# Will this change to a Trainium2 kernel pass its check?

The kernel runs 3 model parts in a row (ditl, mixerb, mamba370) on the 8 cores of one Trainium2 chip. It is written with Tile and Bass and kept as a source tree under src/, which a build step joins into one file. The check builds it, runs it in the instruction-level simulator with the race detector on, and compares the outputs with a reference. The source before the change passes.

## The change

~~~diff
--- a/src/common/exchange.py
+++ b/src/common/exchange.py
@@ -1,6 +1,6 @@
 BUFFER = {
     "mod_a": "mod_all_a", "mod_b": "mod_all_b",
-    "mix_b": "mix_all_b", "mix_a": "mix_all_a",
+    "att_b_0": "part_all_b_0", "att_b_1": "part_all_b_1", "att_a_0": "part_all_a_0", "att_a_1": "part_all_a_1",
     "h2_b": "h2_all_b", "root_b": "root_all_b", "h2_a": "h2_all_a", "root_a": "root_all_a",
     "part_b_0": "part_all_b_0", "part_b_1": "part_all_b_1", "part_a_0": "part_all_a_0", "part_a_1": "part_all_a_1",
     "y0_b": "y0_all_b", "y0_rest": "y0_rest_b", "y0_a": "y0_all_a",
@@ -28,9 +28,9 @@
     def scatter(self, name, mine):
         dims = " ".join("abcd"[: len(mine.shape) - 2])
         self._send(name, mine, rearrange=f"R p S {dims} -> S p R {dims}")
-    def scatter_parts(self, name):
+    def scatter_parts(self, name, mine=None):
         for half in ("_0", "_1"):
-            self.scatter(name + half, self.prog.sb(name + half))
+            self.scatter(name + half, self.prog.sb((mine or name) + half))
     def let_pass(self, buffer):
         nc = self.prog.nc
         nc.gpsimd.keepalive_nop([nc.gpsimd.lower_ap(self.prog.sb(buffer)[:])])
--- a/src/common/memory_map.py
+++ b/src/common/memory_map.py
@@ -59,7 +59,8 @@
 _put("w_q", [128, 8, 128], BF16, "boot", "qkv")
 _put("w_k", [128, 8, 128], BF16, "boot", "qkv")
 _put("w_v", [128, 8, 128], BF16, "boot", "qkv")
-_put("w_o", [128, 8, 1024], BF16, "boot", "proj")
+_put("w_o", [128, 1024], BF16, "boot", "attn")
+_at["next"] += 14_336
 _put("w_up", [128, 8, 512], BF16, "boot", "ffn")
 for _n in "01":
     _put("w_dn_" + _n, [128, 2, 1024], BF16, "boot", "sum0")
@@ -99,7 +100,7 @@
 for _h in "ba":
     _put("hid_" + _h, [128, 4, 256], BF16, "ffn", "sum0", at=_x - 8192 if _h == "b" else None)
     for _n in "01":
-        _put(f"part_{_h}_{_n}", [128, 8, 4, 32], BF16, "ffn", "sum1")
+        _put(f"part_{_h}_{_n}", [128, 8, 4, 32], BF16, "attn", "sum1")
 _put("rows_t", [1, 4, 768], BF16, "proj", "sum0", at=WORK)
 _put("w_up2", [128, 8, 512], BF16, "proj", "ffn", at=BUFFERS["hT"][0])
 _put("pre", [128, 4, 256], F32, "ffn", "ffn", at=BUFFERS["w_q"][0])
@@ -148,7 +149,6 @@
 _put("mod_all_a", [128, 8, 16], F32, "boot", "end", at=164_864)
 _put("mod_all_b", [128, 8, 32], F32, "boot", "end")
 for _h in "ba":
-    _put("mix_all_" + _h, [128, 8, 32], BF16, "boot", "end")
     _put("h2_all_" + _h, [128, 8, 8, 32], BF16, "boot", "sum1")
     for _n in "01":
         _put(f"part_all_{_h}_{_n}", [128, 8, 4, 32], BF16, "boot", "sum1")
--- a/src/common/mlp.py
+++ b/src/common/mlp.py
@@ -20,7 +20,7 @@
         made.append(act.up(nc.scalar.activation(hid[:, m, :], pre[:, m, :], ACTF.Gelu_apprx_tanh, bias=bias[:, m : m + 1])))
     return made
 def down_parts(prog, sec, w, hid, parts, made, groups, free=(), midway=None):
-    nc, pe, act, dve = prog.nc, prog.pe, prog.act, prog.dve
+    nc, pe, act, dve, copied = prog.nc, prog.pe, prog.act, prog.dve, {}
     last = hid.shape[1] - 1
     for m in range(last + 1):
         pe.after(made[m] if made else None)
@@ -41,10 +41,12 @@
             lane.after(ready)
             m_copy = lane.up(nc.vector.tensor_copy(dst, src) if lane is dve else nc.scalar.copy(dst, src))
             sec.free(m_copy, part)
+            copied[bank] = m_copy
             sec.hold(lane, prog.banks.pair(bank // 2))
             if midway and i == len(groups) // 2 - 1:
                 midway()
     sec.hold(pe, hid)
+    return copied
 def rows_of(w):
     return [w[:, m, :] for m in range(w.shape[1])]
 def add_up(prog, sec, out, parts, begun=False):
--- a/src/ditl/attention.py
+++ b/src/ditl/attention.py
@@ -1,5 +1,6 @@
 from concourse import mybir
 from src.common import idle
+from src.common.mlp import down_parts
 from src.ditl import mod, own, qkv
 from src.ditl.config import HALF, ROW_AT
 ALU, ACTF, BF16 = mybir.AluOpType, mybir.ActivationFunctionType, mybir.dt.bfloat16
@@ -7,6 +8,7 @@
 UNITS = [(qt, head) for half in (1, 0) for head in (0, 1) for qt in (2 * half, 2 * half + 1)]
 S_BANKS, ST_BANKS, O_BANKS = (0, 1, 2), (3, 4, 5), (6, 7)
 TURN_AT = 512
+PARTS = ((4, (0, 1)), (3, (2, 3)), (0, (4, 5)), (5, (6, 7)))
 def attend(prog):
     sb, pe, act, dve = prog.sb, prog.pe, prog.act, prog.dve
     with prog.section("attention") as sec:
@@ -29,6 +31,7 @@
         a.scale("b")
         a.exped[2] = mod.rest(prog, sec, a.exped[2])
         a.turn("b")
+        a.project("b")
         a.scores(5, 6, 7)
         a.rows(2)
         idle.keep_warm(prog, sec, ST_BANKS[0], 1)
@@ -40,8 +43,9 @@
         a.values(3)
         a.scale("a")
         a.turn("a")
+        a.project("a")
         queries = [a.queries(g) for g in range(4)]
-        sec.hold(pe, *queries, *prog.both("kz"), sb("val"), sb("ident"), sb("neg_max"), *prog.both("probT"), sb("mixed"))
+        sec.hold(pe, *queries, *prog.both("kz"), sb("val"), sb("ident"), sb("neg_max"), *prog.both("probT"), sb("mixed"), sb("w_o"))
         sec.hold(act, *queries, *prog.both("probT"), *prog.banks.pairs)
         sec.hold(dve, sb("stat2"), sb("neg_max"), sb("val"), sb("mixed"), sb("qz_a1"), *prog.banks.pairs)
 class Attention:
@@ -109,5 +113,10 @@
             inst = nc.tensor.transpose(out[:, i, :], sb("mixed")[:, i, :], sb("ident")[:])
         dve.after(pe.up(inst))
         self.sent = dve.up(nc.vector.tensor_copy(dest[:].rearrange("p (b r) t -> p b (r t)", b=2), out))
-        self.sec.free(self.sent, dest)
+    def project(self, half):
+        sb, sec = self.prog.sb, self.sec
+        mix = sb("mixT_" + half)[:].rearrange("p r t -> p (r t)").unsqueeze(1)
+        copied = down_parts(self.prog, sec, [sb("w_o")[:]], mix, self.prog.both("part_" + half), [self.sent], PARTS, free=(None, None, None, self.exped[2]))
+        self.max[3] = copied[0]
+        self.exped[1], self.exped[2], self.exped[3] = (copied[b] for b in (4, 5, 3))
 
--- a/src/ditl/loads.py
+++ b/src/ditl/loads.py
@@ -21,8 +21,8 @@
     mod, w = sb("w_mod_b"), ins["ditl_w_mod"]
     parts = [(mod[:, i : i + 1024], w[:, 2048 + i : 3072 + i]) for i in range(0, 4096, 1024)]
     down = ins["ditl_w_down"]
-    mats = [matrix(sb(n), ins["ditl_" + n][:, :], run=1024) for n in ("w_o", "w_up")]
-    return [(mod, parts)] + mats + [matrix(sb(f"w_dn_{i}"), down[256 * i : 256 * i + 256, :]) for i in range(2)]
+    out = [(mod, parts), (sb("w_o"), [(sb("w_o")[:], ins["ditl_w_o"][:, :])]), matrix(sb("w_up"), ins["ditl_w_up"][:, :], run=1024)]
+    return out + [matrix(sb(f"w_dn_{i}"), down[256 * i : 256 * i + 256, :], run=1024) for i in range(2)]
 def sliced(prog):
     sb, ins, pid = prog.sb, prog.ins, prog.rank["pool"]
     own = [(sb("xo")[32 * i : 32 * i + 32, :], ins["ditl_x"][bass.ds(pid * 32 + 256 * i, 32), :]) for i in range(2)]
@@ -31,5 +31,5 @@
     cores = ("core_a", "core_b", "hbm")
     out = {"ditl_" + n: (None, cores) for n in ("cond", "w_q", "w_k", "w_v", "w_up")}
     out |= {"ditl_" + n: (cores,) for n in ("b_q", "b_k", "b_v", "b_up")}
-    return out | {"ditl_w_mod": (cores, None), "ditl_w_down": (cores, None)}
+    return out | {"ditl_" + n: (cores, None) for n in ("w_mod", "w_o", "w_down")}
 
--- a/src/ditl/plan.py
+++ b/src/ditl/plan.py
@@ -12,7 +12,7 @@
     attention.attend(prog)
     prog.exchange.gather("mod_b", prog.sb("mod_mine_b"))
     for half in "ba":
-        prog.exchange.scatter("mix_" + half, prog.sb("mixT_" + half))
+        prog.exchange.scatter_parts("att_" + half, "part_" + half)
     mod.add_rest(prog)
     own.biases(prog)
 def project(prog):
--- a/src/ditl/proj.py
+++ b/src/ditl/proj.py
@@ -1,6 +1,7 @@
 from concourse import mybir
 from src.common import idle
 from src.common.elementwise import along
+from src.common.mlp import add_up
 from src.common.own_norm import center, deviation, squares
 from src.ditl import fold
 from src.ditl.config import EPS, FT, GATE1, OWN
@@ -15,7 +16,7 @@
         idle.keep_warm(prog, sec, WARM_BANK, 2)
         squares(prog, sec, sb("h2_b")[:], center(prog, sec, sb("h2_b"), sb("x1h_b"), SUM_BANK, rounded))
         complete(prog, sec, "b")
-        sec.hold(pe, sb("w_o"), sb("mix_all_b"), sb("b_o_row"), sb("ones_row"))
+        sec.hold(pe, sb("b_o_row"), sb("ones_row"))
         sec.hold(dve, sb("mod"), sb("xoT"))
 def second(prog):
     sb, pe, dve = prog.sb, prog.pe, prog.dve
@@ -31,24 +32,14 @@
         idle.keep_warm(prog, sec, WARM_BANK, 2)
         deviation(prog, sec, sb("root_a"), range(FT), EPS, SQUARE_BANK, squared, rooted)
         idle.keep_warm(prog, sec, WARM_BANK, 7)
-        sec.hold(pe, sb("w_o"), sb("mix_all_a"), sb("b_o_row"), sb("ones_row"))
+        sec.hold(pe, sb("b_o_row"), sb("ones_row"))
         sec.hold(dve, sb("mod"), sb("xoT"))
 def attend_out(prog, sec, half):
-    nc, pe, w, mix = prog.nc, prog.pe, prog.sb("w_o"), prog.sb("mix_all_" + half)
-    bias, ones = prog.sb("b_o_row"), prog.sb("ones_row")[0:1, 0:OWN]
+    nc, bias, ones = prog.nc, prog.sb("b_o_row"), prog.sb("ones_row")[0:1, 0:OWN]
+    outs = [prog.banks.f32(b)[:, 0 : 4 * OWN] for b in BANKS[half]]
     for i in range(FT):
-        out = prog.banks.f32(BANKS[half][i // 4])[:, i % 4 * OWN : (i % 4 + 1) * OWN]
-        nc.tensor.matmul(out, bias[:, i * 128 : (i + 1) * 128], ones, start=i % 4 == 0, stop=False, skip_group_check=True)
-    done = []
-    for b in range(2):
-        out = prog.banks.f32(BANKS[half][b])
-        for ft in range(4):
-            for s in range(FT):
-                f = (4 * b + ft) * 128
-                inst = nc.tensor.matmul(out[:, ft * OWN : (ft + 1) * OWN], w[:, s, f : f + 128], mix[:, s, :],
-                                        start=False, stop=s == FT - 1, skip_group_check=True)
-        done.append(pe.up(inst))
-    return done
+        nc.tensor.matmul(outs[i // 4][:, i % 4 * OWN : (i % 4 + 1) * OWN], bias[:, i * 128 : (i + 1) * 128], ones, start=i % 4 == 0, stop=False, skip_group_check=True)
+    return [add_up(prog, sec, out, [part], begun=True) for out, part in zip(outs, prog.both("part_all_" + half))]
 def own_of(half):
     return slice(OWN, 2 * OWN) if half == "b" else slice(0, OWN)
 def residual(prog, sec, half, done):
~~~

## Review

Nothing has been read yet. The change moves the output projection into attention and reuses the part buffers for a second exchange. Which files lie in src/, and so where can the memory map, exchange and plan be read?

~~~text
$ wc -l src/*
     1 src/NAME
   206 src/build.py
    27 src/common/arena.py
    14 src/common/banks.py
    44 src/common/consts.py
     4 src/common/elementwise.py
    40 src/common/exchange.py
     7 src/common/idle.py
    39 src/common/lanes.py
    13 src/common/loading.py
   168 src/common/memory_map.py
    61 src/common/mlp.py
    24 src/common/norms.py
    34 src/common/own_norm.py
    28 src/common/program.py
    21 src/common/store.py
    28 src/common/stream.py
   112 src/ditl/attention.py
     9 src/ditl/config.py
    34 src/ditl/ffn.py
    25 src/ditl/finish.py
    28 src/ditl/fold.py
    34 src/ditl/loads.py
    59 src/ditl/mod.py
    38 src/ditl/norm1.py
    24 src/ditl/own.py
    33 src/ditl/plan.py
    67 src/ditl/proj.py
    79 src/ditl/qkv.py
     8 src/main.py
    15 src/mamba370/config.py
    19 src/mamba370/conv.py
    53 src/mamba370/decay.py
    31 src/mamba370/loads.py
    51 src/mamba370/mixing.py
    20 src/mamba370/norm.py
    54 src/mamba370/out.py
    62 src/mamba370/plan.py
    33 src/mamba370/proj.py
    38 src/mamba370/setup.py
    43 src/mixerb/channel_mix.py
    51 src/mixerb/channel_norm.py
    13 src/mixerb/config.py
    33 src/mixerb/fold.py
    14 src/mixerb/gains.py
    28 src/mixerb/loads.py
    11 src/mixerb/plan.py
    37 src/mixerb/sums.py
    51 src/mixerb/token_mix.py
    30 src/mixerb/token_norm.py
    86 src/schedule.py
  2082 total
~~~

The list shows that the memory map, exchange, banks, arena and lanes lie in src/common and the attention code in src/ditl. Where does the memory map place w_o, part_*, mixT_*, hid_* and the receive buffers, and which buffers lie beside them?

~~~text
$ cat -n src/common/memory_map.py | sed -n '1,80p'
1	from concourse import mybir
2	ORDER = (
3	    "boot", "mod", "norm1", "qkv", "attn", "proj", "ffn", "fin",
4	    "tok0", "chan0", "sum0", "tok1", "chan1", "sum1",
5	    "min", "mixing", "mout", "msum", "end",
6	)
7	PHASE = {name: i for i, name in enumerate(ORDER)}
8	F32, BF16 = mybir.dt.float32, mybir.dt.bfloat16
9	SLAB = 212_000
10	BUFFERS = {}
11	_at = {"next": 0}
12	def _put(name, shape, dtype, born, dies, at=None):
13	    size = 4 if dtype == F32 else 2
14	    for d in shape[1:]:
15	        size *= d
16	    off = _at["next"] if at is None else at
17	    BUFFERS[name] = (off, shape, dtype, PHASE[born], PHASE[dies])
18	    _at["next"] = off + size + -size % 32
19	    return _at["next"]
20	_put("ident", [128, 128], BF16, "boot", "end", at=0)
21	_put("zeros", [128, 512], BF16, "boot", "end")
22	_put("steps", [128, 256], BF16, "boot", "end")
23	_put("mask", [128, 128], BF16, "boot", "end")
24	_put("ones", [128, 128], BF16, "boot", "end")
25	_put("td_own", [128, 2, 3, 32], BF16, "boot", "sum1")
26	_put("b_td_own", [1, 2, 32], BF16, "boot", "sum1")
27	_put("b_v", [1, 128], BF16, "boot", "qkv")
28	_put("one", [1, 1], F32, "boot", "end")
29	_put("rms_mine", [128, 32], F32, "sum1", "min")
30	_put("rate", [128, 4], F32, "sum1", "mixing")
31	_put("ones_row", [1, 512], BF16, "boot", "end")
32	_put("vec_a", [14, 128], BF16, "boot", "attn")
33	_put("vec_m", [48, 128], BF16, "boot", "mod")
34	_put("vec_b", [74, 128], BF16, "boot", "attn")
35	_put("col_a", [128, 14], F32, "boot", "end")
36	_put("col_m", [128, 48], F32, "boot", "qkv")
37	_put("col_b", [128, 74], F32, "boot", "end")
38	_put("eps", [128, 2], F32, "boot", "end")
39	_put("power", [128, 2], F32, "boot", "end")
40	_put("heads", [128, 12], BF16, "boot", "end")
41	_put("cond_in", [1, 128], BF16, "boot", "mod")
42	_put("cond", [128, 1], BF16, "mod", "mod")
43	_put("mod_mine_a", [128, 16], F32, "mod", "mod")
44	_put("mod_mine_b", [128, 32], F32, "mod", "mod")
45	_put("mod", [128, 48], F32, "norm1", "end")
46	_put("stat1", [128, 4, 20], F32, "norm1", "norm1")
47	_put("gated", [128, 8], F32, "norm1", "end")
48	_put("shift2", [128, 8], BF16, "proj", "proj")
49	_put("b_up", [128, 4], F32, "proj", "ffn")
50	_put("cen", [128, 8, 32], F32, "proj", "end")
51	_put("sq", [128, 8, 32], BF16, "proj", "end")
52	_put("root_b", [128, 32], F32, "proj", "end")
53	_put("root_a", [128, 32], F32, "proj", "end")
54	_put("stat2", [128, 4], F32, "attn", "attn")
55	_put("neg_max", [128, 8], BF16, "attn", "attn")
56	_put("b_q8", [128, 1], F32, "qkv", "qkv")
57	_put("w_mod_a", [128, 2048], BF16, "boot", "mod", at=11_776)
58	_put("w_mod_b", [128, 4096], BF16, "boot", "mod")
59	_put("w_q", [128, 8, 128], BF16, "boot", "qkv")
60	_put("w_k", [128, 8, 128], BF16, "boot", "qkv")
61	_put("w_v", [128, 8, 128], BF16, "boot", "qkv")
62	_put("w_o", [128, 8, 1024], BF16, "boot", "proj")
63	_put("w_up", [128, 8, 512], BF16, "boot", "ffn")
64	for _n in "01":
65	    _put("w_dn_" + _n, [128, 2, 1024], BF16, "boot", "sum0")
66	for _i in range(2):
67	    _put(f"g_t{_i}", [128, 768], BF16, "boot", "sum1")
68	    _put(f"b_t{_i}", [128, 768], BF16, "boot", "sum1")
69	    _put(f"tu{_i}", [128, 2, 384], BF16, "boot", "sum1")
70	    _put(f"td{_i}", [128, 3, 256], BF16, "boot", "sum1")
71	    _put(f"cu{_i}", [128, 6, 384], BF16, "boot", "sum1")
72	    _put(f"cd{_i}", [128, 3, 768], BF16, "boot", "sum1")
73	_put("w_in", [128, 8, 772], BF16, "boot", "min")
74	_put("w_om", [128, 2, 1024], BF16, "boot", "mout")
75	for _i in range(4):
76	    _x = _put(f"x{_i}", [128, 1024], BF16, "boot", "norm1", at=110_208 if _i == 0 else None)
77	_put("xh", [128, 4, 1024], BF16, "norm1", "norm1")
78	_put("hT", [128, 8, 512], BF16, "norm1", "qkv")
79	WORK = BUFFERS["hT"][0] + 8192
80	for _n in ("b0", "b1", "a0", "a1"):
~~~

The list named the memory map at 168 lines, and its first part is read beside this one. What do lines 81 to 160 say on the part_* and receive buffers?

~~~text
$ cat -n src/common/memory_map.py | sed -n '81,160p'
81	    _put("qz_" + _n, [128, 256], BF16, "boot", "attn")
82	for _n in "01":
83	    _put("kz_" + _n, [128, 512], BF16, "boot", "attn")
84	_put("val", [128, 4, 2, 66], BF16, "boot", "attn")
85	for _i in range(2):
86	    _put(f"probT_{_i}", [128, 4, 256], BF16, "attn", "attn")
87	_put("mixed", [128, 2, 128], BF16, "attn", "attn")
88	_at["next"] = WORK + 11_776
89	_put("xo", [64, 1024], BF16, "boot", "norm1")
90	_put("xoT", [128, 8, 64], F32, "norm1", "proj")
91	for _h in "ba":
92	    _put("mixT_" + _h, [128, 8, 32], BF16, "attn", "proj")
93	    _put("x1_" + _h, [128, 8, 32], F32, "proj", "sum1")
94	    _put("x1h_" + _h, [128, 8, 32], BF16, "proj", "proj")
95	    _put("h2_" + _h, [128, 8, 32], BF16, "proj", "ffn")
96	    _put("y0_" + _h, [128, 8, 32], BF16, "fin", "min")
97	_put("diag", [128, 18, 128], BF16, "boot", "mixing")
98	_put("ub", [128, 4, 260], BF16, "boot", "min")
99	for _h in "ba":
100	    _put("hid_" + _h, [128, 4, 256], BF16, "ffn", "sum0", at=_x - 8192 if _h == "b" else None)
101	    for _n in "01":
102	        _put(f"part_{_h}_{_n}", [128, 8, 4, 32], BF16, "ffn", "sum1")
103	_put("rows_t", [1, 4, 768], BF16, "proj", "sum0", at=WORK)
104	_put("w_up2", [128, 8, 512], BF16, "proj", "ffn", at=BUFFERS["hT"][0])
105	_put("pre", [128, 4, 256], F32, "ffn", "ffn", at=BUFFERS["w_q"][0])
106	_put("y0_rows_b", [128, 2, 1024], BF16, "fin", "tok1", at=BUFFERS["hT"][0])
107	_put("y0_rows_a", [128, 2, 1024], BF16, "fin", "end")
108	_put("ht", [128, 2, 768], BF16, "tok0", "tok1", at=BUFFERS["w_mod_a"][0])
109	_put("u", [128, 3, 768], BF16, "tok0", "sum1")
110	_put("tu_root", [128, 2, 384], BF16, "tok0", "tok1")
111	_put("x1b", [128, 6, 2, 132], BF16, "chan0", "chan1")
112	_put("hidm", [128, 3, 256], BF16, "chan0", "chan1")
113	_put("pre_m", [128, 3, 256], F32, "chan0", "chan1")
114	_put("mean_diag", [128, 2, 128], BF16, "chan0", "chan1")
115	_put("junk", [128, 2, 128], BF16, "chan0", "chan1")
116	_put("wsum", [128, 384], BF16, "fin", "chan1")
117	_put("stat4", [128, 6], F32, "chan0", "chan1")
118	_put("root16", [128, 2], BF16, "chan0", "chan1")
119	_put("b_ch", [128, 3], F32, "fin", "chan1")
120	_put("b_c16", [128, 6], BF16, "fin", "chan1")
121	_at["next"] = WORK + 6144
122	for _i in range(2):
123	    for _n, _f in (("0", 4), ("1", 2)):
124	        _put(f"partm{_i}_{_n}", [128, 8, _f, 32], BF16, f"chan{_i}", f"sum{_i}")
125	_put("x2_own", [128, 6, 32], BF16, "sum0", "sum1")
126	_put("y1", [128, 6, 32], BF16, "sum1", "end")
127	_put("y1_rows", [128, 2, 768], BF16, "min", "end", at=WORK + 3072)
128	_put("stat3", [128, 2, 20], F32, "tok0", "chan1", at=BUFFERS["stat1"][0])
129	_put("uc", [128, 4, 256], BF16, "min", "mixing", at=BUFFERS["w_o"][0])
130	_put("gu", [128, 2, 256], F32, "min", "min")
131	_put("sg", [128, 2, 256], BF16, "min", "mixing")
132	for _n in ("dt_pre", "dt_low", "dt", "neg_run"):
133	    _put(_n, [128, 2, 4], F32, "min", "mixing")
134	_put("a", [128, 2, 4], BF16, "min", "mixing")
135	_put("fade", [128, 4, 384], BF16, "min", "mixing")
136	_put("lf", [128, 4, 384], BF16, "mixing", "mixing")
137	_put("vdt", [128, 2, 256], BF16, "mixing", "mixing")
138	for _n in ("m2", "sqm"):
139	    _put(_n, [128, 2, 256], BF16, "mixing", "mout")
140	for _n, _f in (("0", 5), ("1", 4)):
141	    _put(f"partu_{_n}", [128, 8, _f, 32], BF16, "mout", "msum")
142	_put("rst2", [128, 32], F32, "msum", "msum")
143	_put("tmp2", [128, 8, 32], F32, "msum", "msum")
144	for _n in "01":
145	    _put("y2_" + _n, [128, 4, 32], BF16, "msum", "end")
146	for _n in "01":
147	    _put("y2_row_" + _n, [32, 512], BF16, "msum", "end")
148	_put("mod_all_a", [128, 8, 16], F32, "boot", "end", at=164_864)
149	_put("mod_all_b", [128, 8, 32], F32, "boot", "end")
150	for _h in "ba":
151	    _put("mix_all_" + _h, [128, 8, 32], BF16, "boot", "end")
152	    _put("h2_all_" + _h, [128, 8, 8, 32], BF16, "boot", "sum1")
153	    for _n in "01":
154	        _put(f"part_all_{_h}_{_n}", [128, 8, 4, 32], BF16, "boot", "sum1")
155	_put("y0_all_a", [128, 8, 8, 32], BF16, "boot", "end")
156	_put("y0_all_b", [128, 8, 6, 32], BF16, "boot", "end")
157	_put("y0_rest_b", [128, 8, 2, 32], BF16, "boot", "end")
158	_put("rms_all", [128, 8, 32], F32, "boot", "end")
159	for _n, _f, _g in (("0", 4, 5), ("1", 2, 4)):
160	    _put("partm_all_" + _n, [128, 8, _f, 32], BF16, "boot", "end")
~~~

The list named exchange.py with 40 lines. How does a send pick its buffer and its semaphore, and does anything assume that each buffer is sent to once?

~~~text
$ cat -n src/common/exchange.py | sed -n '1,40p'
1	BUFFER = {
2	    "mod_a": "mod_all_a", "mod_b": "mod_all_b",
3	    "mix_b": "mix_all_b", "mix_a": "mix_all_a",
4	    "h2_b": "h2_all_b", "root_b": "root_all_b", "h2_a": "h2_all_a", "root_a": "root_all_a",
5	    "part_b_0": "part_all_b_0", "part_b_1": "part_all_b_1", "part_a_0": "part_all_a_0", "part_a_1": "part_all_a_1",
6	    "y0_b": "y0_all_b", "y0_rest": "y0_rest_b", "y0_a": "y0_all_a",
7	    "partm0_0": "partm_all_0", "partm0_1": "partm_all_1", "x2": "x2_all",
8	    "partm1_0": "partm_all_0", "partm1_1": "partm_all_1", "y1": "y1_all",
9	    "rms": "rms_all", "partu_0": "partu_all_0", "partu_1": "partu_all_1",
10	    "y2_0": "y2_all_0", "y2_1": "y2_all_1",
11	}
12	class Exchange:
13	    def __init__(self, prog):
14	        self.prog = prog
15	        self.slot = {name: i for i, name in enumerate(BUFFER)}
16	    def open(self):
17	        outs = [self.prog.sb(name)[:] for name in dict.fromkeys(BUFFER.values())]
18	        return self.prog.tc.collective(replica_groups=[list(range(8))], sems=len(BUFFER), shared_outs=outs)
19	    def attach(self, handle):
20	        self.handle = handle
21	    def _send(self, name, mine, **pattern):
22	        sem, every = self.handle.sems[self.slot[name]], self.prog.sb(BUFFER[name])
23	        inc = self.handle.remote_dma_broadcast_einops(every[:], mine[:], remote_sem=sem, **pattern)
24	        self.handle.wait_inc(sem, inc, acquire=[every[:]])
25	    def gather(self, name, mine):
26	        dims = " ".join("abcd"[: len(mine.shape) - 1])
27	        self._send(name, mine, repeat=f"R p {dims} -> S p R {dims}")
28	    def scatter(self, name, mine):
29	        dims = " ".join("abcd"[: len(mine.shape) - 2])
30	        self._send(name, mine, rearrange=f"R p S {dims} -> S p R {dims}")
31	    def scatter_parts(self, name):
32	        for half in ("_0", "_1"):
33	            self.scatter(name + half, self.prog.sb(name + half))
34	    def let_pass(self, buffer):
35	        nc = self.prog.nc
36	        nc.gpsimd.keepalive_nop([nc.gpsimd.lower_ap(self.prog.sb(buffer)[:])])
37	    def settle(self, queue, loaded):
38	        engine = {"sp": self.prog.nc.sync}[queue]
39	        names = [name for name in dict.fromkeys(BUFFER.values()) if not name.startswith("y2")] + loaded
40	        engine.keepalive_nop([engine.lower_ap(self.prog.sb(name)[:]) for name in names])
~~~

The list named attention.py with 112 lines. Which banks, lanes and order does the attention use, and what do max, exped and sent mean for the new project step?

~~~text
$ cat -n src/ditl/attention.py | sed -n '1,80p'
1	from concourse import mybir
2	from src.common import idle
3	from src.ditl import mod, own, qkv
4	from src.ditl.config import HALF, ROW_AT
5	ALU, ACTF, BF16 = mybir.AluOpType, mybir.ActivationFunctionType, mybir.dt.bfloat16
6	X = mybir.AxisListType.X
7	UNITS = [(qt, head) for half in (1, 0) for head in (0, 1) for qt in (2 * half, 2 * half + 1)]
8	S_BANKS, ST_BANKS, O_BANKS = (0, 1, 2), (3, 4, 5), (6, 7)
9	TURN_AT = 512
10	def attend(prog):
11	    sb, pe, act, dve = prog.sb, prog.pe, prog.act, prog.dve
12	    with prog.section("attention") as sec:
13	        a = Attention(prog, sec)
14	        a.scores(0, 1, 2)
15	        v = [qkv.values(prog, sec, 0)]
16	        a.scores(3)
17	        a.rows(0)
18	        v.append(qkv.values(prog, sec, 1))
19	        a.exponentials(0)
20	        a.rows(1)
21	        v.append(qkv.values(prog, sec, 2))
22	        qkv.copy_values(prog, 0, v[1])
23	        a.exponentials(1)
24	        v.append(qkv.values(prog, sec, 3))
25	        a.ready = qkv.copy_values(prog, 1, v[3])
26	        a.scores(4)
27	        a.values(0)
28	        a.values(1)
29	        a.scale("b")
30	        a.exped[2] = mod.rest(prog, sec, a.exped[2])
31	        a.turn("b")
32	        a.scores(5, 6, 7)
33	        a.rows(2)
34	        idle.keep_warm(prog, sec, ST_BANKS[0], 1)
35	        a.exponentials(2)
36	        a.rows(3, dve)
37	        a.exponentials(3)
38	        own.turn(prog, sec, a.filled[3])
39	        a.values(2)
40	        a.values(3)
41	        a.scale("a")
42	        a.turn("a")
43	        queries = [a.queries(g) for g in range(4)]
44	        sec.hold(pe, *queries, *prog.both("kz"), sb("val"), sb("ident"), sb("neg_max"), *prog.both("probT"), sb("mixed"))
45	        sec.hold(act, *queries, *prog.both("probT"), *prog.banks.pairs)
46	        sec.hold(dve, sb("stat2"), sb("neg_max"), sb("val"), sb("mixed"), sb("qz_a1"), *prog.banks.pairs)
47	class Attention:
48	    def __init__(self, prog, sec):
49	        self.prog, self.sec = prog, sec
50	        self.max, self.filled, self.exped, self.valued = {}, {}, {}, {}
51	        self.tiles = 0
52	    def queries(self, group):
53	        return self.prog.sb(f"qz_{'ba'[group // 2]}{group % 2}")
54	    def scores(self, *units):
55	        prog, nc, sb, pe, dve = self.prog, self.prog.nc, self.prog.sb, self.prog.pe, self.prog.dve
56	        for u in units:
57	            (qt, head), out = UNITS[u], prog.banks.f32(S_BANKS[u % 3])
58	            pe.after(self.max.get(u - 3), self.filled.get((u - 3) // 2))
59	            m = pe.up(nc.tensor.matmul(out, self.queries(u // 2)[:, qt % 2 * 128 : (qt % 2 + 1) * 128], sb(f"kz_{head}")[:], start=True, stop=True))
60	            dve.after(m)
61	            self.max[u] = dve.up(nc.vector.tensor_reduce(sb("neg_max")[:, u : u + 1], out, X, ALU.max, negate=True))
62	    def rows(self, group, lane=None):
63	        prog, nc, sb, pe, lane = self.prog, self.prog.nc, self.prog.sb, self.prog.pe, lane or self.prog.act
64	        at, bank = ROW_AT[group % 2], prog.banks.f32(S_BANKS[(2 * group + 1) % 3])
65	        pe.after(self.max[2 * group + 1])
66	        for i in range(2):
67	            u = 2 * group + i
68	            inst = nc.tensor.matmul(bank[at : at + 1, i * 128 : (i + 1) * 128], sb("neg_max")[:, u : u + 1], sb("ident")[:], start=True, stop=True)
69	        lane.after(pe.up(inst))
70	        dst, src = self.queries(group)[at : at + 1, :], bank[at : at + 1, 0:HALF]
71	        self.filled[group] = lane.up(nc.scalar.copy(dst, src) if lane is prog.act else nc.vector.tensor_copy(dst, src))
72	    def exponentials(self, group):
73	        prog, nc, sb, pe, act, head = self.prog, self.prog.nc, self.prog.sb, self.prog.pe, self.prog.act, group % 2
74	        prob = sb(f"probT_{head}")
75	        pe.after(self.filled[group])
76	        for pair in range(2):
77	            n = self.tiles
78	            self.tiles += 1
79	            out = prog.banks.f32(ST_BANKS[n % 3])
80	            pe.after(self.exped.get(n - 3))
~~~

Placement was shown: part_b_* follows hid_b over x1 and x2, part_a_* follows hid_a onto xh, and the gap left after the smaller w_o keeps w_up at its offset. A second send to each part_all buffer uses its own semaphore slot. What does the rest of attention.py show on exped, valued and sent?

~~~text
$ cat -n src/ditl/attention.py | sed -n '80,112p'
80	            pe.after(self.exped.get(n - 3))
81	            for i in range(2):
82	                kt = 2 * pair + i
83	                inst = nc.tensor.matmul(out[:, i * HALF : (i + 1) * HALF], sb(f"kz_{head}")[:, kt * 128 : (kt + 1) * 128], self.queries(group)[:],
84	                                        start=True, stop=True)
85	            act.after(pe.up(inst), self.valued.get(group - 2))
86	            self.exped[n] = act.up(nc.scalar.activation(prob[:, 2 * pair : 2 * pair + 2, :].rearrange("p k q -> p (k q)"), out, ACTF.Exp))
87	    def values(self, group):
88	        prog, nc, sb, pe, head = self.prog, self.prog.nc, self.prog.sb, self.prog.pe, group % 2
89	        prob = sb(f"probT_{head}")
90	        pe.after(self.exped[2 * group + 1], self.ready, self.sent if group == 2 else None)
91	        for i in range(2):
92	            out = prog.banks.f32(O_BANKS[i])[:, head * 66 : head * 66 + 65]
93	            for kt in range(4):
94	                inst = nc.tensor.matmul(out, prob[:, kt, i * 128 : (i + 1) * 128], sb("val")[:, kt, head, 0:65], start=kt == 0, stop=kt == 3)
95	        self.valued[group] = pe.up(inst)
96	    def scale(self, half):
97	        prog, nc, sb, dve = self.prog, self.prog.nc, self.prog.sb, self.prog.dve
98	        out = prog.banks.wide(O_BANKS[0] // 2, 132).rearrange("p b (h e) -> p b h e", h=2)
99	        inv = sb("stat2")[:].rearrange("p (b h) -> p b h", b=2)
100	        dve.after(self.valued[1 if half == "b" else 3])
101	        dve.after(dve.up(nc.vector.reciprocal(inv, out[:, :, :, 64])))
102	        self.scaled = dve.up(nc.vector.tensor_tensor(sb("mixed")[:].rearrange("p b (h e) -> p b h e", h=2), out[:, :, :, 0:64],
103	                                                     inv.unsqueeze(3).to_broadcast([128, 2, 2, 64]), ALU.mult))
104	    def turn(self, half):
105	        prog, nc, sb, pe, dve = self.prog, self.prog.nc, self.prog.sb, self.prog.pe, self.prog.dve
106	        dest, out = sb("mixT_" + half), prog.banks.pair(O_BANKS[0] // 2)[:].bitcast(BF16).rearrange("p (b c) -> p b c", b=2)[:, :, TURN_AT : TURN_AT + 128]
107	        pe.after(self.scaled)
108	        for i in range(2):
109	            inst = nc.tensor.transpose(out[:, i, :], sb("mixed")[:, i, :], sb("ident")[:])
110	        dve.after(pe.up(inst))
111	        self.sent = dve.up(nc.vector.tensor_copy(dest[:].rearrange("p (b r) t -> p b (r t)", b=2), out))
112	        self.sec.free(self.sent, dest)
~~~

The exchange lines showed separate slots per name for one shared receive buffer. In mlp.py, how does down_parts pick banks, waits and copying engines, and which indices does it expect of parts and of the optional free tuple?

~~~text
$ cat -n src/common/mlp.py | sed -n '1,61p'
1	from concourse import mybir
2	ALU, ACTF = mybir.AluOpType, mybir.ActivationFunctionType
3	N = 256
4	def up_gelu(prog, sec, w, tiles, hid, bias, banks, scale):
5	    nc, pe, dve = prog.nc, prog.pe, prog.dve
6	    outs, done = [prog.banks.f32(banks[m])[:, 0:N] for m in range(hid.shape[1])], []
7	    for m, out in enumerate(outs):
8	        for k, tile in enumerate(tiles):
9	            inst = nc.tensor.matmul(out, w[:, k, m * 128 : (m + 1) * 128], tile, start=k == 0, stop=k == len(tiles) - 1)
10	        done.append(pe.up(inst))
11	    sec.hold(pe, w)
12	    sec.hold(dve, *(prog.banks.pair(pair) for pair in sorted({b // 2 for b in banks})))
13	    return gelu_scaled(prog, outs, done, scale[0], scale[1], hid, bias)
14	def gelu_scaled(prog, outs, done, factor, pre, hid, bias, first=0):
15	    nc, act, dve = prog.nc, prog.act, prog.dve
16	    made = []
17	    for m, out in enumerate(outs, first):
18	        dve.after(done[m - first])
19	        act.after(dve.up(nc.vector.tensor_tensor(pre[:, m, :], out, factor, ALU.mult)))
20	        made.append(act.up(nc.scalar.activation(hid[:, m, :], pre[:, m, :], ACTF.Gelu_apprx_tanh, bias=bias[:, m : m + 1])))
21	    return made
22	def down_parts(prog, sec, w, hid, parts, made, groups, free=(), midway=None):
23	    nc, pe, act, dve = prog.nc, prog.pe, prog.act, prog.dve
24	    last = hid.shape[1] - 1
25	    for m in range(last + 1):
26	        pe.after(made[m] if made else None)
27	        for i, (bank, tiles) in enumerate(groups):
28	            if m == 0 and i < len(free):
29	                pe.after(free[i])
30	            out = prog.banks.f32(bank)
31	            for k, ft in enumerate(tiles):
32	                inst = nc.tensor.matmul(out[:, k * N : (k + 1) * N], w[m][:, ft * 128 : (ft + 1) * 128], hid[:, m, :],
33	                                        start=m == 0 and k == 0, stop=m == last, skip_group_check=True)
34	            if m < last:
35	                continue
36	            ready = pe.up(inst)
37	            src = out[:, 0 : len(tiles) * N].rearrange("p (f r t) -> p f r t", f=len(tiles), r=8)
38	            part, first = parts[tiles[0] // 4], tiles[0] % 4
39	            dst = part[:, :, first : first + len(tiles), :].rearrange("p r f t -> p f r t")
40	            lane = (dve, act)[bank % 2]
41	            lane.after(ready)
42	            m_copy = lane.up(nc.vector.tensor_copy(dst, src) if lane is dve else nc.scalar.copy(dst, src))
43	            sec.free(m_copy, part)
44	            sec.hold(lane, prog.banks.pair(bank // 2))
45	            if midway and i == len(groups) // 2 - 1:
46	                midway()
47	    sec.hold(pe, hid)
48	def rows_of(w):
49	    return [w[:, m, :] for m in range(w.shape[1])]
50	def add_up(prog, sec, out, parts, begun=False):
51	    nc, pe, at = prog.nc, prog.pe, 0
52	    for part in parts:
53	        view = part[:].rearrange("p s f t -> p s (f t)")
54	        n = view.shape[2]
55	        for s in range(8):
56	            inst = nc.tensor.matmul(out[:, at : at + n], prog.sb("ident")[:], view[:, s], start=s == 0 and not begun, stop=s == 7, skip_group_check=begun)
57	        at += n
58	        m = pe.up(inst)
59	        sec.free(m, part)
60	    sec.free(m, prog.sb("ident"))
61	    return m
~~~

The first attention lines showed that from unit 3 on each unit's bank waits on a max entry, and on a filled entry where one was made. In lanes.py, what does after, up and hold do, and can a wait on a lane be met by an earlier or a later increment?

~~~text
$ cat -n src/common/lanes.py | sed -n '1,39p'
1	ENGINES = ("pe", "act", "dve", "pool")
2	class Lane:
3	    def __init__(self, tc, name, engine):
4	        self.name, self.eng, self.n = name, engine, 0
5	        self.sem = tc.alloc_semaphore("lane_" + name)
6	    def up(self, inst):
7	        inst.then_inc(self.sem, 1)
8	        self.n += 1
9	        return (self, self.n)
10	    def after(self, *marks):
11	        for m in marks:
12	            if m is not None:
13	                self.eng.wait_ge(m[0].sem, m[1])
14	class Section:
15	    def __init__(self, prog, name):
16	        self.prog, self.name, self.done, self.held = prog, name, {}, []
17	    def __enter__(self):
18	        for lane in self.prog.lanes:
19	            lane.n = 0
20	        self.guard = self.prog.tc.tile_critical(name=self.name, done=self.done)
21	        self.guard.__enter__()
22	        return self
23	    def free(self, mark, *tensors):
24	        self.done.setdefault((mark[0].sem, mark[1]), []).extend(t[:] for t in tensors)
25	    def hold(self, lane, *tensors):
26	        self.held.append((lane, tensors))
27	    def loaded(self, sem, count, *tensors):
28	        self.done.setdefault((sem, count), []).extend(t[:] for t in tensors)
29	    def __exit__(self, kind, value, trace):
30	        if kind is None:
31	            for lane, tensors in [h for h in self.held if h[0].n]:
32	                self.free((lane, lane.n), *tensors)
33	            for lane in self.prog.lanes:
34	                if lane.n:
35	                    self.done.setdefault((lane.sem, lane.n), [])
36	        return self.guard.__exit__(kind, value, trace)
37	def make_lanes(tc):
38	    nc = tc.nc
39	    return [Lane(tc, n, e) for n, e in zip(ENGINES, (nc.tensor, nc.scalar, nc.vector, nc.gpsimd))]
~~~

The phases of the map alone do not show the program's order. In ditl/plan.py, in which order are the sends and the attention issued?

~~~text
$ cat -n src/ditl/plan.py | sed -n '1,33p'
1	from src.common import consts
2	from src.ditl import attention, ffn, finish, mod, norm1, own, proj, qkv
3	def modulate(prog):
4	    mod.first(prog)
5	    prog.exchange.gather("mod_a", prog.sb("mod_mine_a"))
6	    consts.columns(prog, "m", 7)
7	    mod.add_ones(prog)
8	def begin(prog):
9	    norm1.normalize(prog)
10	    qkv.project(prog)
11	def attend(prog):
12	    attention.attend(prog)
13	    prog.exchange.gather("mod_b", prog.sb("mod_mine_b"))
14	    for half in "ba":
15	        prog.exchange.scatter("mix_" + half, prog.sb("mixT_" + half))
16	    mod.add_rest(prog)
17	    own.biases(prog)
18	def project(prog):
19	    exchange, sb = prog.exchange, prog.sb
20	    proj.first(prog)
21	    exchange.gather("h2_b", sb("h2_b"))
22	    proj.second(prog)
23	    for name in ("root_b", "h2_a", "root_a"):
24	        exchange.gather(name, sb(name))
25	def feed_forward(prog):
26	    sb, exchange = prog.sb, prog.exchange
27	    ffn.both(prog, "b")
28	    exchange.scatter_parts("part_b")
29	    ffn.up(prog, "a")
30	    ffn.down(prog, "a", 0)
31	    consts.columns(prog, "b", 7)
32	    finish.finish(prog, "b")
33	    exchange.gather("y0_b", sb("y0_b")[:, 0:6, :])
~~~

Open hazards remain: warm matmuls on bank 3 against the new act copy of bank 3, mod.rest in bank 5, and reuse of part_all and part bytes. What does keep_warm write and wait for?

~~~text
$ cat -n src/common/idle.py | sed -n '1,7p'
1	SETS = {"silu": "silu_and_others", "exp": "natural_log_exp_and_others", "gelu": "gelu_apprx_tanh_and_others"}
2	def table(prog, name):
3	    prog.nc.scalar.preload_act_table_set(SETS[name])
4	def keep_warm(prog, sec, bank, n):
5	    for _ in range(n):
6	        inst = prog.nc.tensor.matmul(prog.banks.f32(bank), prog.sb("zeros")[:, 0:128], prog.sb("zeros")[:], start=True, stop=True)
7	    sec.free(prog.pe.up(inst), prog.sb("zeros"), prog.banks.pair(bank // 2))
~~~

keep_warm overwrites one whole bank on the PE and waits for nothing, so the call at attention.py line 34 needs an earlier wait that covers the act copy of bank 3. In mod.py, what bank and lanes does the rest step use, and what mark does it return as exped[2]?

~~~text
$ cat -n src/ditl/mod.py | sed -n '1,59p'
1	from concourse import mybir
2	from src.common import idle
3	ALU, X = mybir.AluOpType, mybir.AxisListType.X
4	BANK, COND_BANK = 6, 4
5	REST_BANK = 5
6	FIRST = {"a": 0, "b": 16}
7	def project(prog, sec):
8	    nc, sb, pe, act = prog.nc, prog.sb, prog.pe, prog.act
9	    w, cond, mine, ps = sb("w_mod_a"), sb("cond"), sb("mod_mine_a"), prog.banks.f32(BANK)
10	    idle.table(prog, "silu")
11	    row, col = sb("cond_in"), prog.banks.f32(COND_BANK)[:, 0:1]
12	    m = pe.up(nc.tensor.matmul(col, row[:], sb("ones_row")[0:1, 0:1], start=True, stop=True))
13	    sec.free(m, row, sb("ones_row"))
14	    act.after(m)
15	    m = act.up(nc.scalar.activation(cond[:], col, mybir.ActivationFunctionType.Silu))
16	    sec.free(m, prog.banks.pair(COND_BANK // 2))
17	    pe.after(m)
18	    for g in range(mine.shape[1]):
19	        inst = nc.tensor.matmul(ps[:, g : g + 1], w[:, g * 128 : (g + 1) * 128], cond[:], start=True, stop=True)
20	    m = pe.up(inst)
21	    sec.free(m, w, cond)
22	    act.after(m)
23	    m = act.up(nc.scalar.copy(mine[:], ps[:, 0 : mine.shape[1]]))
24	    sec.free(m, mine, prog.banks.pair(BANK // 2))
25	    idle.table(prog, "exp")
26	def rest(prog, sec, free):
27	    nc, sb = prog.nc, prog.sb
28	    prog.pe.after(free)
29	    w, cond, mine, ps = sb("w_mod_b"), sb("cond"), sb("mod_mine_b"), prog.banks.f32(REST_BANK)
30	    for g in range(mine.shape[1]):
31	        inst = nc.tensor.matmul(ps[:, g : g + 1], w[:, g * 128 : (g + 1) * 128], cond[:], start=True, stop=True)
32	    m = prog.pe.up(inst)
33	    sec.free(m, w, cond)
34	    prog.act.after(m)
35	    m = prog.act.up(nc.scalar.copy(mine[:], ps[:, 0 : mine.shape[1]]))
36	    sec.free(m, mine)
37	    return m
38	def add_up(prog, sec, part):
39	    nc, sb, dve = prog.nc, prog.sb, prog.dve
40	    every, first = sb("mod_all_" + part), FIRST[part]
41	    out = sb("mod")[:, first : first + every.shape[2]]
42	    dve.after(dve.up(nc.vector.tensor_reduce(out, every[:].rearrange("p r g -> p g r"), X, ALU.add)))
43	    m = dve.up(nc.vector.tensor_tensor(out, out, sb("col_m")[:, first : first + every.shape[2]], ALU.add))
44	    sec.free(m, every, sb("col_m"), sb("mod"))
45	    return m
46	def first(prog):
47	    with prog.section("mod_a") as sec:
48	        project(prog, sec)
49	def add_rest(prog):
50	    with prog.section("mod_sum") as sec:
51	        add_up(prog, sec, "b")
52	def add_ones(prog):
53	    nc, col, pool = prog.nc, prog.sb("col_m"), prog.pool
54	    with prog.section("mod_ones") as sec:
55	        for c in (1, 4):
56	            m = pool.up(nc.gpsimd.tensor_scalar(col[:, 8 * c : 8 * c + 8], col[:, 8 * c : 8 * c + 8], 1.0, None, ALU.add))
57	        sec.free(m, col)
58	def view(prog):
59	    return prog.sb("mod")[:].rearrange("p (c t) -> p c t", c=6)
~~~

mod.py lines 29 and 34 to 37 show bank 5 read by the act copy whose mark becomes exped[2], which the fourth group waits for. That mark precedes the act copy of bank 3, so it gives line 34 no cover. Reuse of part_all is still open between cores. In ffn.py, do the up and down steps read h2_all before part_b is made, and which banks and groups do they use?

~~~text
$ cat -n src/ditl/ffn.py | sed -n '1,34p'
1	from concourse import mybir
2	from src.common import idle
3	from src.common.mlp import down_parts, rows_of, up_gelu
4	from src.common.elementwise import along
5	from src.ditl.config import FT, OWN
6	ALU = mybir.AluOpType
7	UP_BANKS, DOWN = (0, 1, 2, 3), ((4, (0, 1)), (5, (2, 3)), (6, (4, 5)), (7, (6, 7)))
8	def both(prog, half):
9	    with prog.section("ffn_" + half) as sec:
10	        _down(prog, sec, half, _up(prog, sec, half))
11	def up(prog, half):
12	    with prog.section("ffn_up_" + half) as sec:
13	        _up(prog, sec, half)
14	def down(prog, half, step):
15	    with prog.section(f"ffn_down_{half}{step}") as sec:
16	        _down(prog, sec, half, None, DOWN[step : step + 1])
17	def _up(prog, sec, half):
18	    sb, h2, hid, root = prog.sb, prog.sb("h2_all_" + half), prog.sb("hid_" + half), prog.sb("root_all_" + half)
19	    idle.table(prog, "gelu")
20	    made = up_gelu(prog, sec, sb("w_up2"), [h2[:, :, ft, :] for ft in range(FT)], hid, sb("b_up")[:], UP_BANKS,
21	                   scale=(root[:].rearrange("p r t -> p (r t)"), sb("pre")))
22	    sec.hold(prog.act, hid, sb("b_up"), sb("pre"))
23	    sec.hold(prog.dve, root, sb("pre"))
24	    sec.hold(prog.pe, h2)
25	    return made
26	def _down(prog, sec, half, made, groups=DOWN):
27	    nc, sb, pool = prog.nc, prog.sb, prog.pool
28	    hid, x1 = sb("hid_" + half), sb("x1_" + half)
29	    w = prog.both("w_dn")
30	    down_parts(prog, sec, rows_of(w[0]) + rows_of(w[1]), hid, prog.both("part_" + half), made, groups)
31	    sec.hold(prog.pe, *w)
32	    if groups[-1] == DOWN[-1]:
33	        m = pool.up(nc.gpsimd.tensor_tensor(x1[:], x1[:], along(sb("gated")[:], OWN), ALU.add))
34	        sec.free(m, x1, sb("gated"))
~~~

ffn.py lines 18 to 21 and 30 show that part_b comes from hid_b, made from h2_all_b, so every core's h2_b send, issued after its proj_b section, precedes reuse of part_all_b.

## Verdict

1. The change projects inside attention through down_parts, sends att parts into part_all_*, and shards w_o by rows.
2. Memory: x0 at 110208 plus 4 x 2048 gives 118400, so part_b_* lies at 112256 to 116352 and part_a_* at 118400 to 122496; x and xh die in norm1. w_o keeps its span (2048 + 14336 = 16384).
3. Receive buffers: each send name has its own semaphore slot. part_b needs h2_all_b from all cores (ffn.py 18 to 21), sent after proj_b read part_all_b; half a is alike. Closed on those lines.
4. Bank 5 waits for the mod.rest mark (mod.py 28 to 37). Later scores and exponentials wait for copied[0], [4], [5], [3]. Closed.
5. Weighs most: bank 3. Group (3, (2, 3)) is copied by act (mlp.py 40). attention.py line 34 then runs keep_warm on bank 3, which waits for nothing (idle.py 4 to 7). Formerly values(1) waited for exped[3]. Now the PE waits after project("b") are filled[1], max[2], copied[0], max[4] and max[5]. filled[1] precedes the copy, the others are dve marks, and dve waits for the PE. The first act mark awaited that covers copied[3] is filled[2] in exponentials(2), after line 34; copied[3] itself, as exped[3], is awaited in exponentials(3). The PE write and act read of bank 3 are unordered: it fires.

Forecast: data race.

## The check

~~~text
tile_stack_ditl_mixerb_mamba370.py: 49 modules, 1928 lines
E   concourse.bass_interp.WorkerRaceCondition: Worker process crashed during simulation: 1 (exit code 1), 2 (exit code 1), 3 (exit code 1), 4 (exit code 1), 5 (exit code 1), 6 (exit code 1), 7 (exit code 1), 8 (exit code 1)
E   Worker 1 raised bass_rust.PsumBankConflict: PSUM bank conflict (core 0): PE WRITE(pair1) and the earlier Activation READ(pair1) both use PSUM bank 3, partitions 0-31, and nothing orders them: the earlier instruction is Activation instruction #38 and engine PE is only synchronized with Activation instructions through #37. Two engines may not access one 2048-byte PSUM bank within the same 32-partition quadrant at the same time, reads included and whether or not their bytes overlap (here partitions 0-127 on Activation and 0-127 on PE): the bank is one single-ported RAM per partition and the hardware does not arbitrate. On trn2 the NEFF runs to completion and NRT reports TRAINIUM_NC_ERROR_TYPE_PSUM_COLLISION (NRT_EXEC_COMPLETED_WITH_ERR, code 1004), a colliding read can return corrupted data and a colliding Activation or DVE write is mostly dropped; measured for every pairing of a PE write, an Activation read or write and a DVE read or write in one block, clean across quadrants and across banks. Order the two with a semaphore wait, or put them on different banks. (neuron-cc's schedul
E   Prior Instruction I-751 : ACT TensorCopy wait:S[stream_sp2]>=64 out=[dt.bfloat16@timed_kernel/part_b_0_185_set+64:[[1024, 128], [32, 2], [128, 8], [1, 32]]] in=[dt.float32@pair1_set+512:[[1024, 128], [1, 512]]]  update:S[lane_act]++1 layer=timed_kernel
E   Current Instruction I-780 :  PE Matmult out=[dt.float32@pair1_set+512:[[1024, 128], [1, 512]]] in=[dt.bfloat16@timed_kernel/zeros_95_set:[[512, 128], [1, 512]], dt.bfloat16@timed_kernel/zeros_95_set:[[512, 128], [1, 128]]] start_tensor_calc=True stop_tensor_calc=True tile_size=(128, 128) tile_position=(0, 0)  update:S[lane_pe]++1 layer=timed_kernel
E   Prior READ AP: PhysicalAccessPattern(ap=[[1024, 128], [1, 512]], offset=512, dtype=dt.float32, dynamic_ap_info=None, memref='pair1', memsetref='pair1_set', shape_register=None, bass_ap=None)
E   Current WRITE AP: PhysicalAccessPattern(ap=[[1024, 128], [1, 512]], offset=512, dtype=dt.float32, dynamic_ap_info=None, memref='pair1', memsetref='pair1_set', shape_register=None, bass_ap=None)
E   Prior Instruction Traceback:
E     File "test_sim_stack_ditl_mixerb_mamba370.py", line 1161, in test_tile_stack_ditl_mixerb_mamba370
E       _rtest()
E     File "test_sim_stack_ditl_mixerb_mamba370.py", line 867, in test_tile_stack_ditl_mixerb_mamba370
E       _ret = tile_stack_ditl_mixerb_mamba370_kernel(tc, ins, outs)
E     File "src/main.py:8, in tile_stack_ditl_mixerb_mamba370_kernel
E       schedule__run(tc, ins, outs)
E     File "src/schedule.py:27, in schedule__run
E       ditl_plan__attend(prog)
E     File "src/ditl/plan.py:12, in ditl_plan__attend
E       ditl_attention__attend(prog)
E     File "src/ditl/attention.py:34, in ditl_attention__attend
E       a.project("b")
E     File "src/ditl/attention.py:119, in project
E       copied = common_mlp__down_parts(self.prog, sec, [sb("w_o")[:]], mix, self.prog.both("part_" + half), [self.sent], ditl_attention__PARTS, free=(None, None, None, self.exped[2]))
E     File "src/common/mlp.py:42, in common_mlp__down_parts
E       m_copy = lane.up(nc.vector.tensor_copy(dst, src) if lane is dve else nc.scalar.copy(dst, src))
E   Current Instruction Traceback:
E     File "test_sim_stack_ditl_mixerb_mamba370.py", line 1161, in test_tile_stack_ditl_mixerb_mamba370
E       _rtest()
E     File "test_sim_stack_ditl_mixerb_mamba370.py", line 867, in test_tile_stack_ditl_mixerb_mamba370
E       _ret = tile_stack_ditl_mixerb_mamba370_kernel(tc, ins, outs)
E     File "src/main.py:8, in tile_stack_ditl_mixerb_mamba370_kernel
E       schedule__run(tc, ins, outs)
E     File "src/schedule.py:27, in schedule__run
E       ditl_plan__attend(prog)
E     File "src/ditl/plan.py:12, in ditl_plan__attend
E       ditl_attention__attend(prog)
E     File "src/ditl/attention.py:37, in ditl_attention__attend
E       common_idle__keep_warm(prog, sec, ditl_attention__ST_BANKS[0], 1)
E     File "src/common/idle.py:6, in common_idle__keep_warm
E       inst = prog.nc.tensor.matmul(prog.banks.f32(bank), prog.sb("zeros")[:, 0:128], prog.sb("zeros")[:], start=True, stop=True)
E   (The other workers' errors are in this exception's `raised`, and on stderr.)
1 failed
~~~

## Finding the cause

The output answers the question: the PE write from keep_warm at attention.py line 37 conflicts with the act copy of bank 3 from project("b") at line 34, as the PE is synchronized with act only through instruction 37. Does a wait on the bank 3 mark before keep_warm let the kernel pass?

PsumBankConflict names PSUM bank 3: instruction I-751, the Activation copy into part_b_0 from down_parts (mlp.py line 42), called by a.project("b") at attention.py line 34, and instruction I-780, the PE matmul of keep_warm at attention.py line 37. PARTS, added by the change, puts tiles 2 and 3 in bank 3 and its copy on act. keep_warm writes the whole bank and waits for nothing. Before the change the last act read of bank 3 ahead of keep_warm was exped[3], and values(1) had the PE wait for it. Now project stores the copy's mark in exped[3], but the PE waits for that mark only in exponentials(3), and the first later act mark it waits for is filled[2] in exponentials(2), one line after keep_warm. The waits of scores(5, 6, 7) and rows(2) name dve marks and the older filled[1], so the PE is synchronized with act only through #37, while the copy is #38.

~~~diff
--- a/src/ditl/attention.py
+++ b/src/ditl/attention.py
@@ -34,6 +34,7 @@
         a.project("b")
         a.scores(5, 6, 7)
         a.rows(2)
+        pe.after(a.exped[3])
         idle.keep_warm(prog, sec, ST_BANKS[0], 1)
         a.exponentials(2)
         a.rows(3, dve)
~~~

The bank 3 conflict goes away, since the PE waits for the act copy's mark before the warm matmul. No cycle arises, as that copy waits for PE matmuls that stand earlier. The check then likely passes; the remaining doubt is a second hazard that this stop hid, or the rounding of the bf16 parts.

~~~text
tile_stack_ditl_mixerb_mamba370.py: 49 modules, 1929 lines
Relative error of output 0 in the simulator: 2.447e-03
Relative error of output 1 in the simulator: 4.921e-03
Relative error of output 2 in the simulator: 6.466e-03
1 passed
~~~

## Why

In src/ditl/attention.py the change calls project("b"), where down_parts in src/common/mlp.py has act copy PSUM bank 3 into part_b_0. After rows(2), keep_warm has the PE write bank 3 and brings no wait itself. The run stopped with PsumBankConflict: the copy was Activation instruction #38, the PE synchronized only through #37. The first PE wait that covers the copy, on filled[2] in exponentials(2), came after keep_warm. With pe.after(a.exped[3]) put before keep_warm and nothing else altered, the check passed.

To carry away: in attention the warm matmul on bank 3 held where the PE had already waited for the last act read of that bank (in values(1) before the change, by the added wait in the version that passed), and failed where a newer act read had no such wait.

Read before the verdict: src/common/memory_map.py:1-80, src/common/memory_map.py:81-160, src/common/exchange.py:1-40, src/ditl/attention.py:1-80, src/ditl/attention.py:80-112, src/common/mlp.py:1-61, src/common/lanes.py:1-39, src/ditl/plan.py:1-33, src/common/idle.py:1-7, src/ditl/mod.py:1-59, src/ditl/ffn.py:1-34.
